# Will this change to a Trainium2 kernel pass its check?

The kernel runs 3 model parts in a row (beit, dsv2, gptneo) on the 8 cores of one Trainium2 chip. It is written with Tile and Bass and kept as a source tree under src/, which a build step joins into one file. The check builds it, runs it in the instruction-level simulator with the race detector on, and compares the outputs with a reference. The source before the change passes.

## The change

~~~diff
--- a/src/beit/attention.py
+++ b/src/beit/attention.py
@@ -26,6 +26,6 @@
     nc.tensor.wait_ge(s.dve, at[2])
     nc.tensor.wait_ge(s.act, at[1])
     at, left = attend(nc, arena, c, s, at, [512] * 8, scores, t.p, t.small[:, 8:40], (3, 7),
-                      lambda n: t.pt[:, n // 4, :, n % 4 * 128:n % 4 * 128 + 128], (0, 2, 4, 6), {0: (5, (2, 3)), 1: (8, (6, 7))}, mix, leave)
+                      lambda n: t.pt[:, n // 4, :, n % 4 * 128:n % 4 * 128 + 128], (0, 1, 2, 4, 5, 6), {0: (5, (2, 3)), 1: (8, (6, 7))}, mix, leave)
     return at
 
--- a/src/beit/loads.py
+++ b/src/beit/loads.py
@@ -11,5 +11,9 @@
     for name, w, key in (("wq", t.wq, "w_q"), ("wk", t.wk, "w_k"), ("wv", t.wv, "w_v"), ("wo", t.wo, "w_o"),
                          ("wup", t.wup, "w_up"), ("wdn", t.wdn, "w_down")):
         out["beit." + name] = (w[:], tiles(ins["beit_" + key][:, :]))
+    out |= {"beit.bob": (t.bob[:], ins["beit_b_o"][:].partition_broadcast(64)),
+            "beit.lsa": (t.lsa[:], ins["beit_ls_a"][:].partition_broadcast(64))}
     return out
+def own_rows(t, ins, pid):
+    return {"beit.xown": (t.xown[:], ins["beit_x"][bass.ds(pid * 64, 64), :])}
 
--- a/src/beit/norm_in.py
+++ b/src/beit/norm_in.py
@@ -1,8 +1,8 @@
 from concourse import mybir
-from src.common import consts
 from src.common.consts import first_column
 from src.common.order import NUMBER
 from src.common.sems import RING
+from src.common.warm import warm
 ALU = mybir.AluOpType
 ACT = mybir.ActivationFunctionType
 ON_ACT = (2, 3, 6, 7)
@@ -35,20 +35,16 @@
             turn = nc.tensor.transpose(out, t.h[:, i, k * 128:(k + 1) * 128], c.eye[:])
             if i == 3 and k % 2:
                 turn.then_inc(s.pe, 1)
-        if i == 2:
-            consts.turn_columns(nc, arena, c, s, "a", 7)
-    nc.vector.wait_ge(s.pe, 1)
-    consts.keep_columns(nc, arena, c, s, "a", 7)
-    nc.scalar.wait_ge(s.dve, 10)
-    nc.vector.wait_ge(s.dve, 10)
+        if i < 3:
+            warm(nc, arena, c, 6, 4)
     for k in range(8):
         src = arena.bank16(k // 2)[:, (k % 2) * 512:(k % 2 + 1) * 512]
         gain, bias = c.cols_a[:, g + k:g + k + 1], c.cols_a[:, b + k:b + k + 1]
         if k in ON_ACT:
-            nc.scalar.wait_ge(s.pe, 2 + k // 2)
+            nc.scalar.wait_ge(s.pe, 1 + k // 2)
             nc.scalar.activation(t.hT[:, k, :], src, ACT.Identity, bias=bias, scale=gain).then_inc(s.act, 1)
         else:
-            nc.vector.wait_ge(s.pe, 2 + k // 2)
+            nc.vector.wait_ge(s.pe, 1 + k // 2)
             nc.vector.tensor_scalar(t.hT[:, k, :], src, gain, bias, ALU.mult, ALU.add).then_inc(s.dve, 1)
-    return 5, 15, 14, 3
+    return 4, 15, 13, 3
 
--- a/src/beit/out_proj.py
+++ b/src/beit/out_proj.py
@@ -1,18 +1,13 @@
-import concourse.bass as bass
 from concourse import mybir
 from src.common.consts import first_column
 from src.common.order import NUMBER
 from src.common.sems import RING
 ALU = mybir.AluOpType
 ACT = mybir.ActivationFunctionType
-def load(nc, t, ins):
-    pid = nc.gpsimd.partition_id()
-    nc.gpsimd.dma_start(t.bob[:], ins["beit_b_o"][:].partition_broadcast(64))
-    nc.gpsimd.dma_start(t.lsa[:], ins["beit_ls_a"][:].partition_broadcast(64))
-    nc.gpsimd.dma_start(t.xown[:], ins["beit_x"][bass.ds(pid * 64, 64), :])
-    return pid
 def residual(nc, c, t, s):
     bd, ls = first_column("beit_b_down"), first_column("beit_ls_m")
+    for load in (NUMBER["beit.xown"], NUMBER["beit.bob"], NUMBER["beit.lsa"]):
+        nc.gpsimd.wait_ge(s.ring[load % RING], 16 * (load // RING + 1))
     nc.gpsimd.tensor_tensor(t.xres[:], t.bob[:], t.lsa[:], ALU.mult).then_inc(s.pool, 1)
     nc.gpsimd.wait_ge(s.pool, 1)
     nc.gpsimd.tensor_tensor(t.xres[:], t.xres[:], t.xown[:], ALU.add).then_inc(s.pool, 1)
--- a/src/beit/qkv.py
+++ b/src/beit/qkv.py
@@ -1,7 +1,7 @@
 from concourse import mybir
 from src.beit import config
 from src.beit.norm_in import ON_ACT
-from src.common.consts import first_column, keep_columns, turn_columns
+from src.common.consts import first_column
 from src.common.order import NUMBER
 from src.common.sems import RING
 ALU = mybir.AluOpType
@@ -35,8 +35,5 @@
     mm.then_inc(s.pe, 1)
     nc.scalar.wait_ge(s.pe, pe + 3)
     nc.scalar.copy(t.v[:, :, :], arena.bank(6).rearrange("p (r e) -> p r e", r=4)).then_inc(s.act, 1)
-    turn_columns(nc, arena, c, s, "b", 7)
-    nc.vector.wait_ge(s.pe, pe + 4)
-    keep_columns(nc, arena, c, s, "b", 7)
-    return pe + 4, act + 2, dve + 2, pool
+    return pe + 3, act + 2, dve + 1, pool
 
--- a/src/beit/stages.py
+++ b/src/beit/stages.py
@@ -1,31 +1,38 @@
 from src.beit import attention as mix
-from src.beit import finish, mlp, norm_in, out_proj, qkv
+from src.beit import finish, loads, mlp, norm_in, out_proj, qkv
 from src.common import consts
 from src.common.exchange import EVERY, gather, scatter
 from src.common.sems import settle
+from src.common.warm import warm
+from src.dsv2 import loads as dsv2_loads
 from src.dsv2 import weights
 def flat(x):
     return x[:].rearrange("p r k c -> p r (k c)")
 def start(k):
-    nc, c, t = k.nc, k.c, k.b
-    nc.scalar.preload_act_table_set("natural_log_exp_and_others")
-    consts.load_columns(nc, c, k.ins, "a", nc.scalar)
+    nc, c, s, t = k.nc, k.c, k.s, k.b
     done = {}
     with k.tc.tile_critical(name="loads_in", done=done):
         k.load(done, "beit.x0", "beit.hank1", [t.x, t.wq, t.wk, t.wv, t.hank])
-    consts.load_columns(nc, c, k.ins, "b", nc.sync)
+    consts.build(nc, c)
+    done = {}
+    with k.tc.tile_critical(name="columns", done=done):
+        nc.scalar.preload_act_table_set("natural_log_exp_and_others")
+        consts.load_columns(nc, c, s, k.ins)
+        at = consts.turn_columns(nc, k.arena, c, s)
+        done[(s.dve, at[2])] = [c.cols_a[:], c.cols_b[:]]
+        at = weights.diagonals(nc, c, k.d, s, at)
+        warm(nc, k.arena, c, 5, 12)
+        settle(done, s, at, [c.rows_a, c.rows_b, c.eye, c.ones, k.d.diag, *[k.arena.banks[i] for i in (5, 6, 7)]])
+    pid = nc.sync.partition_id()
+    k.loads |= loads.own_rows(t, k.ins, pid) | dsv2_loads.own_rows(k.d, k.ins, pid)
     done = {}
     with k.tc.tile_critical(name="loads_out", done=done):
-        k.load(done, "beit.wo", "dsv2.wkvr1", [t.wo, k.d.wqr, k.d.wkvr])
-    consts.build(nc, c)
+        k.load(done, "beit.xown", "dsv2.gates", [t.xown, t.bob, t.lsa, t.wo, k.d.wqr, k.d.wkvr, k.d.cs, k.d.kcs, k.d.gates])
 def residual(k):
-    nc, tc, c, s, t = k.nc, k.tc, k.c, k.s, k.b
-    pid = out_proj.load(nc, t, k.ins)
-    done = {}
-    with tc.tile_critical(name="beit_res", done=done):
-        at = out_proj.residual(nc, c, t, s)
+    c, s, t, done = k.c, k.s, k.b, {}
+    with k.tc.tile_critical(name="beit_res", done=done):
+        at = out_proj.residual(k.nc, c, t, s)
         settle(done, s, at, [t.xres, t.bob, t.lsa, t.xown, t.bls, c.cols_a])
-    return pid
 def attention(k):
     nc, tc, arena, c, s, t = k.nc, k.tc, k.arena, k.c, k.s, k.b
     done = {}
@@ -34,7 +41,7 @@
         at = qkv.run(nc, arena, c, t, s, at)
         at = mix.run(nc, arena, c, t, s, at)
         settle(done, s, at, [t.x, t.h, t.hT, t.stats, t.aggr, t.small, t.wq, t.wk, t.wv, t.qT, t.kT, t.v, t.p, t.pt, t.mixT, t.hank,
-                             c.eye, c.flip, c.rows_a, c.rows_b, c.cols_a, c.cols_b, c.eps6, *arena.banks])
+                             c.eye, c.flip, c.ones, c.cols_a, c.eps6, *arena.banks])
 def feed_forward(k):
     nc, tc, arena, c, s, t = k.nc, k.tc, k.arena, k.c, k.s, k.b
     land = [t.mixr, t.hall0, t.hall1, t.yall0, t.yall1, t.yall2, t.yall3]
@@ -43,7 +50,8 @@
         done = {}
         with tc.tile_critical(name="beit_out", done=done):
             nc.sync.wait_ge(s.pe, 1)
-            k.load(done, "dsv2.wkvr2", "beit.wup", [k.d.wkvr, t.wup])
+            k.load(done, "dsv2.wkvr2", "beit.wdn", [k.d.wkvr, t.wup, t.wdn])
+            warm(nc, arena, c, 4, 8)
             at = out_proj.project(nc, arena, t, s)
             at = weights.fold_query(nc, arena, c, k.d, s, at, range(4))
             at = out_proj.norm(nc, arena, c, t, s, at)
@@ -51,7 +59,7 @@
             done[(s.dve, at[2])] = [t.hs1[:]]
             at = out_proj.turn_residual(nc, arena, c, t, s, at)
             settle(done, s, at, [t.mixr, t.wo, t.lsa, t.xres, t.x1, t.stats, t.aggr, t.small, t.hn, t.x1bT, t.bls, k.d.diag, k.d.wqr, k.d.wqc,
-                                 c.eye, c.eye32, c.cols_a, c.eps6, *arena.banks])
+                                 c.eye, c.eye32, c.ones, c.cols_a, c.eps6, *arena.banks])
         for p in range(2):
             gather(cc, 1 + p, flat((t.hall0, t.hall1)[p]), (t.hs0, t.hs1)[p][:].rearrange("p k c -> p (k c)"))
         done = {}
@@ -64,7 +72,7 @@
         done = {}
         with tc.tile_critical(name="beit_mlp", done=done):
             nc.sync.wait_ge(s.pe, 1)
-            k.load(done, "beit.wdn", "dsv2.wo", [t.wdn, k.d.lift, k.d.wo])
+            k.load(done, "dsv2.lift", "dsv2.wg0", [k.d.lift, k.d.wo, k.d.wg])
             at = mlp.up(nc, arena, c, t, s)
             done[(s.pe, at[0])] = [t.wup[:], t.hall0[:], t.hall1[:]]
             at = mlp.down(nc, arena, t, s, at)
@@ -73,19 +81,20 @@
             settle(done, s, at, [t.wdn, t.hid, c.cols_a, *arena.banks])
         for p in range(4):
             scatter(cc, 3 + p, flat((t.yall0, t.yall1, t.yall2, t.yall3)[p]), flat((t.ysrc0, t.ysrc1, t.ysrc2, t.ysrc3)[p]))
-        nc.scalar.preload_act_table_set("natural_log_exp_and_others")
         done = {}
         with tc.tile_critical(name="beit_end", done=done):
+            nc.scalar.preload_act_table_set("natural_log_exp_and_others")
             at = finish.run(nc, arena, c, t, s)
             done[(s.dve, at[2] - 1)] = [t.h00[:]]
             settle(done, s, at, [t.yall0, t.yall1, t.yall2, t.yall3, t.y0T, t.x1bT, t.sq, t.rinv, t.h01, c.eye, c.ones, c.cols_a, c.eps6,
                                  *[arena.banks[i] for i in (1, 2, 4, 5, 6)]])
+def rows(k):
+    t, s, done = k.b, k.s, {}
+    with k.tc.tile_critical(name="beit_rows", done=done):
+        at = finish.natural(k.nc, k.arena, k.c, t, s)
+        settle(done, s, at, [t.y0T, t.y0, k.c.eye, k.arena.banks[3]])
 def output(k, cc, n):
-    nc, t, s = k.nc, k.b, k.s
-    done = {}
-    with k.tc.tile_critical(name="beit_rows", done=done):
-        at = finish.natural(nc, k.arena, k.c, t, s)
-        settle(done, s, at, [t.y0T, t.y0, k.c.eye, k.arena.banks[3]])
+    nc, t = k.nc, k.b
     gather(cc, n, k.rows0[:, :], t.y0[:], "R p c -> S (R p) c")
     nc.sync.dma_start(k.outs[0][:, :], k.rows0[:, :])
 
--- a/src/common/consts.py
+++ b/src/common/consts.py
@@ -40,17 +40,18 @@
     g.memset(c.eps5[:], 1e-5)
     g.memset(c.mask[:], 0.0)
     g.affine_select(c.mask[:], c.mask[:], [[-1, P]], ALU.is_ge, MASKED, base=0, channel_multiplier=1)
-def load_columns(nc, c, ins, group, engine):
-    rows, at = (c.rows_a if group == "a" else c.rows_b), 0
-    for key, n in COLUMNS[group]:
-        engine.dma_start(rows[at:at + n, :], ins[key][:].rearrange("(k p) -> k p", p=P))
-        at += n
-def turn_columns(nc, arena, c, s, group, bank):
-    n = sum(n for _, n in COLUMNS[group])
-    rows = c.rows_a if group == "a" else c.rows_b
-    nc.tensor.transpose(arena.bank16(bank)[:, 0:n], rows[0:n, :], c.eye[0:n, 0:n]).then_inc(s.pe, 1)
-def keep_columns(nc, arena, c, s, group, bank):
-    n = sum(n for _, n in COLUMNS[group])
-    cols = c.cols_a if group == "a" else c.cols_b
-    nc.vector.tensor_copy(cols[:, 0:n], arena.bank16(bank)[:, 0:n]).then_inc(s.dve, 1)
+def load_columns(nc, c, s, ins):
+    for group, rows, sem in (("a", c.rows_a, s.cols_a), ("b", c.rows_b, s.cols_b)):
+        at = 0
+        for key, n in COLUMNS[group]:
+            nc.scalar.dma_start(rows[at:at + n, :], ins[key][:].rearrange("(k p) -> k p", p=P)).then_inc(sem, 16)
+            at += n
+def turn_columns(nc, arena, c, s):
+    for i, (group, rows, cols, sem, bank) in enumerate((("a", c.rows_a, c.cols_a, s.cols_a, 7), ("b", c.rows_b, c.cols_b, s.cols_b, 6))):
+        n, out = sum(n for _, n in COLUMNS[group]), arena.bank16(bank)
+        nc.tensor.wait_ge(sem, 16 * len(COLUMNS[group]))
+        nc.tensor.transpose(out[:, 0:n], rows[0:n, :], c.eye[0:n, 0:n]).then_inc(s.pe, 1)
+        nc.vector.wait_ge(s.pe, i + 1)
+        nc.vector.tensor_copy(cols[:, 0:n], out[:, 0:n]).then_inc(s.dve, 1)
+    return 2, 0, 2, 0
 
--- a/src/common/order.py
+++ b/src/common/order.py
@@ -1,11 +1,12 @@
 ORDER = (
     "beit.x0", "beit.x1", "beit.x2", "beit.x3", "beit.wq", "beit.wk", "beit.wv", "beit.hank0", "beit.hank1",
-    "beit.wo", "dsv2.wqr", "dsv2.wkvr0", "dsv2.wkvr1",
-    "dsv2.wkvr2", "dsv2.wkvr3", "beit.wup",
-    "beit.wdn", "dsv2.lift", "dsv2.wo",
-    "gptneo.k0", "gptneo.k1", "dsv2.wg0", "dsv2.wu0",
+    "beit.xown", "beit.bob", "beit.lsa", "beit.wo", "dsv2.wqr", "dsv2.wkvr0", "dsv2.wkvr1",
+    "dsv2.cs0", "dsv2.cs1", "dsv2.cs2", "dsv2.cs3", "dsv2.kcs0", "dsv2.kcs1", "dsv2.kcs2", "dsv2.kcs3", "dsv2.gates",
+    "dsv2.wkvr2", "dsv2.wkvr3", "beit.wup", "beit.wdn",
+    "dsv2.lift", "dsv2.wo", "dsv2.wg0",
+    "gptneo.k0", "gptneo.k1", "dsv2.wu0",
     "dsv2.wg1", "dsv2.sg1", "dsv2.wu1", "dsv2.su1", "dsv2.wd0", "dsv2.wd1", "dsv2.wd2", "dsv2.wd3",
-    "gptneo.wq", "gptneo.wk", "gptneo.wv", "gptneo.v0", "gptneo.v1", "gptneo.wo",
+    "gptneo.wq", "gptneo.wk", "gptneo.wv", "gptneo.v0", "gptneo.v1", "gptneo.wo", "gptneo.bo",
 )
 NUMBER = {name: n for n, name in enumerate(ORDER)}
 
--- a/src/common/sems.py
+++ b/src/common/sems.py
@@ -2,6 +2,7 @@
 class Sems:
     def __init__(self, tc):
         self.pe, self.act, self.dve, self.pool, self.sp = (tc.alloc_semaphore(n) for n in ("pe", "act", "dve", "pool", "sp"))
+        self.cols_a, self.cols_b = tc.alloc_semaphore("cols_a"), tc.alloc_semaphore("cols_b")
         self.ring = [tc.alloc_semaphore(f"ring{i}") for i in range(RING)]
 def settle(done, s, at, tensors):
     for sem, value in zip((s.pe, s.act, s.dve, s.pool), at):
--- /dev/null
+++ b/src/common/warm.py
@@ -0,0 +1,4 @@
+def warm(nc, arena, c, bank, n):
+    for _ in range(n):
+        nc.tensor.matmul(arena.bank(bank), c.ones[:], c.eye[:].unsqueeze(1).broadcast_to([128, 4, 128]), start=True, stop=True)
+
--- a/src/dsv2/loads.py
+++ b/src/dsv2/loads.py
@@ -1,3 +1,4 @@
+import concourse.bass as bass
 from src.dsv2.config import SPLIT
 def tiles(ap):
     return ap.rearrange("(k p) n -> p k n", p=128)
@@ -18,5 +19,12 @@
     out["dsv2.wd1"] = (t.wd[0:64, 5, :], down[0, 640:704, :])
     out["dsv2.wd2"] = (t.wd[64:128, 5, :], shared[0:64, :])
     out["dsv2.wd3"] = (t.wd[0:112, 6, :], shared[64:176, :])
+    for q in range(4):
+        table = ins["dsv2_cos" if q < 2 else "dsv2_sin"]
+        out[f"dsv2.cs{q}"] = (t.cs[:, :, q * 32:(q + 1) * 32], table[:, :].rearrange("(i p) c -> p i c", p=128))
+    out["dsv2.gates"] = (t.gates[:, 0, :], ins["dsv2_gates"][:, 0].partition_broadcast(128))
     return out
+def own_rows(t, ins, pid):
+    own = bass.ds((pid * 64 + 256) % 384, 64)
+    return {f"dsv2.kcs{q}": (t.kcs[:, q * 32:(q + 1) * 32], ins["dsv2_cos" if q < 2 else "dsv2_sin"][own, :]) for q in range(4)}
 
--- a/src/dsv2/stages.py
+++ b/src/dsv2/stages.py
@@ -2,16 +2,12 @@
 from src.beit import stages as beit
 from src.common.exchange import EVERY, gather, scatter
 from src.common.sems import settle
+from src.common.warm import warm
 from src.dsv2 import attention as mix
 from src.dsv2 import config, down as out_sums, experts as hidden, finish as total, latents, lift, out_proj, query, weights
 from src.gptneo import stages as gptneo
 def start(k):
     nc, c, s, t = k.nc, k.c, k.s, k.d
-    weights.load_tables(nc, t, k.ins)
-    done = {}
-    with k.tc.tile_critical(name="dsv2_diag", done=done):
-        at = weights.diagonals(nc, c, t, s)
-        settle(done, s, at, [t.diag, c.eye, c.cols_b])
     done = {}
     with k.tc.tile_critical(name="dsv2_tables", done=done):
         at = weights.tables(nc, k.arena, c, t, s, config.SCALE)
@@ -19,50 +15,54 @@
 def attention(k):
     nc, tc, arena, c, s, t, b = k.nc, k.tc, k.arena, k.c, k.s, k.d, k.b
     land = [t.hT0, t.hT1, t.resid, t.lat, t.mix0, t.mix1]
-    with tc.collective(replica_groups=EVERY, shared_outs=[x[:] for x in land] + [k.rows0[:, :]], sems=7) as cc:
+    with tc.collective(replica_groups=EVERY, shared_outs=[x[:] for x in land], sems=6) as cc:
         for n, (dst, src) in enumerate(((t.hT0, b.h00), (t.hT1, b.h01))):
             gather(cc, n, beit.flat(dst), src[:].rearrange("p k c -> p (k c)"))
         scatter(cc, 2, beit.flat(t.resid), b.y0T[:].rearrange("p d (s k) c -> p (d s) (k c)", k=2))
         done = {}
         with tc.tile_critical(name="dsv2_entry", done=done):
             at = latents.project(nc, arena, c, t, s, (b.h00, b.h01))
+            warm(nc, arena, c, 6, 6)
             query.first_half(nc, arena, t)
             at = latents.turn(nc, arena, c, t, s, at)
             done[(s.dve, at[2])] = [t.lsrc[:]]
             at = query.second_half(nc, arena, t, s, at)
             settle(done, s, at, [b.h00, b.h01, t.wkvc, t.wqc, t.latn, t.ktmp, t.krot, t.kcs, t.small, t.hT0, t.hT1, t.qn, t.qr, t.qtab,
-                                 c.eye, c.cols_b, c.eps6, *[arena.banks[i] for i in (0, 1, 2, 3, 4, 5, 7)]])
+                                 c.eye, c.ones, c.cols_b, c.eps6, *arena.banks])
         gather(cc, 3, beit.flat(t.lat), t.lsrc[:].rearrange("p k c -> p (k c)"))
-        beit.output(k, cc, 6)
+        beit.rows(k)
         done = {}
         with tc.tile_critical(name="dsv2_mix", done=done):
             nc.sync.wait_ge(s.pe, 1)
-            k.load(done, "gptneo.k0", "dsv2.wu0", [k.g.kp, t.wg, t.wu])
+            k.load(done, "gptneo.k0", "dsv2.wu0", [k.g.kp, t.wu])
+            warm(nc, arena, c, 0, 10)
             at = lift.run(nc, arena, t, s)
             at, first = mix.run(nc, arena, c, t, s, at)
             done[(s.act, first)] = [t.mixs0[:]]
             settle(done, s, at, [t.lat, t.latv, t.lift, t.kn, t.v, t.qn, t.qr, t.p, t.pt, t.small, t.mixs1, t.resid, t.residg,
-                                 c.eye, c.mask, c.cols_b, *arena.banks])
+                                 c.eye, c.ones, c.mask, c.cols_b, *arena.banks])
         for h, (dst, src) in enumerate(((t.mix0, t.mixs0), (t.mix1, t.mixs1))):
             gather(cc, 4 + h, dst[:], src[:])
 def experts(k):
     nc, tc, arena, c, s, t = k.nc, k.tc, k.arena, k.c, k.s, k.d
-    with tc.collective(replica_groups=EVERY, shared_outs=[x[:] for x in (t.xg0, t.xg1, t.ssall, t.x2all)], sems=4) as cc:
+    with tc.collective(replica_groups=EVERY, shared_outs=[x[:] for x in (t.xg0, t.xg1, t.ssall, t.x2all)] + [k.rows0[:, :]], sems=5) as cc:
         done = {}
         with tc.tile_critical(name="dsv2_out", done=done):
+            warm(nc, arena, c, 3, 14)
             at = out_proj.run(nc, arena, c, t, s)
             done.update({(s.dve, 1): [t.xgs0[:]], (s.dve, 4): [t.xgs1[:]], (s.dve, 5): [t.x2T[:]]})
-            settle(done, s, at, [t.wo, t.mix0, t.mix1, t.resid, t.residg, t.x2T, t.sq, t.ssrow, c.ones, c.cols_b,
-                                 *[arena.banks[i] for i in (0, 1, 2)]])
+            settle(done, s, at, [t.wo, t.mix0, t.mix1, t.resid, t.residg, t.x2T, t.sq, t.ssrow, c.ones, c.eye, c.cols_b,
+                                 *[arena.banks[i] for i in (0, 1, 2, 3)]])
         gather(cc, 0, t.xg0[:], t.xgs0[:])
         gather(cc, 1, t.xg1[:], t.xgs1[:])
         gather(cc, 2, t.ssall[:], t.ssrow[:], "R p c -> S (R p) c")
         gather(cc, 3, t.x2all[:], t.x2T[:, :, 368:384], "R p m c -> S p R m c")
+        beit.output(k, cc, 4)
     gptneo.keys(k)
     done = {}
     with tc.tile_critical(name="dsv2_up", done=done):
         nc.sync.wait_ge(s.pe, 1)
-        k.load(done, "dsv2.wg1", "gptneo.wo", [t.wg, t.wu, t.wd, k.g.wq, k.g.wk, k.g.wv, k.g.vp, k.g.wo])
+        k.load(done, "dsv2.wg1", "gptneo.bo", [t.wg, t.wu, t.wd, k.g.wq, k.g.wk, k.g.wv, k.g.vp, k.g.wo, k.g.bo])
         at = hidden.up(nc, arena, c, t, s)
         settle(done, s, at, [t.xg0, t.xg1, t.wg, t.wu, t.ssall, t.rst, t.rstg, t.gates, t.t1, t.t2, t.sil, t.hid, c.ones32, c.eps6,
                              *[arena.banks[i] for i in range(5)]])
@@ -79,20 +79,22 @@
         at = out_sums.last_tokens(nc, arena, t, s)
         settle(done, s, at, [t.hid, t.wd, t.y16s, *[arena.banks[i] for i in (4, 5, 6, 7)]])
     gather(cc, 0, t.y16all[:], t.y16s[:], "R p c -> S (R p) c")
-def down(k, cc, m):
+def down(k, m, receivers):
     nc, arena, s, t = k.nc, k.arena, k.s, k.d
     done = {}
     with k.tc.tile_critical(name=f"dsv2_down{m}", done=done):
-        at = out_sums.piece(nc, arena, t, s, m, range(8))
+        at = out_sums.piece(nc, arena, t, s, m, receivers)
         settle(done, s, at, [t.hid, t.wd, (t.ysrc0, t.ysrc1)[m], *[arena.banks[i] for i in range(4)]])
+def spread(k, cc, m):
+    t = k.d
     scatter(cc, 1 + m, (t.yall0, t.yall1)[m][:], (t.ysrc0, t.ysrc1)[m][:])
-def finish(k, cc):
+def finish(k, m):
     nc, arena, s, t = k.nc, k.arena, k.s, k.d
-    for m in range(2):
-        done = {}
-        with k.tc.tile_critical(name=f"dsv2_end{m}", done=done):
-            at = total.run(nc, arena, k.c, t, s, m)
-            settle(done, s, at, [(t.yall0, t.yall1)[m], t.x2T, t.y1T, t.y1n, k.c.eye, arena.banks[4 + m], arena.banks[6 + m]])
-    gather(cc, 3, k.rows1[:, :].rearrange("(a p) c -> p a c", p=128), t.y1n[:], "R p a c -> S p a (R c)")
-    nc.sync.dma_start(k.outs[1][:, :], k.rows1[:, :])
+    done = {}
+    with k.tc.tile_critical(name=f"dsv2_end{m}", done=done):
+        at = total.run(nc, arena, k.c, t, s, m)
+        settle(done, s, at, [(t.yall0, t.yall1)[m], t.x2T, t.y1T, t.y1n, k.c.eye, arena.banks[4 + m], arena.banks[6 + m]])
+def output(k, cc):
+    gather(cc, 3, k.rows1[:, :].rearrange("(a p) c -> p a c", p=128), k.d.y1n[:], "R p a c -> S p a (R c)")
+    k.nc.sync.dma_start(k.outs[1][:, :], k.rows1[:, :])
 
--- a/src/dsv2/weights.py
+++ b/src/dsv2/weights.py
@@ -1,24 +1,17 @@
-import concourse.bass as bass
 from concourse import mybir
 from src.common.consts import first_column
 from src.common.order import NUMBER
 from src.common.sems import RING
 ALU = mybir.AluOpType
 ACT = mybir.ActivationFunctionType
-def load_tables(nc, t, ins):
-    pid = nc.sync.partition_id()
-    own = bass.ds((pid * 64 + 256) % 384, 64)
-    for q in range(4):
-        src = ins["dsv2_cos" if q < 2 else "dsv2_sin"]
-        nc.sync.dma_start(t.cs[:, :, q * 32:(q + 1) * 32], src[:, :].rearrange("(i p) c -> p i c", p=128))
-        nc.sync.dma_start(t.kcs[:, q * 32:(q + 1) * 32], src[own, :])
-    nc.sync.dma_start(t.gates[:, 0, :], ins["dsv2_gates"][:, 0].partition_broadcast(128))
-def diagonals(nc, c, t, s):
+def diagonals(nc, c, t, s, at):
+    pe, act, dve, pool = at
     g = first_column("dsv2_g_a")
+    nc.vector.wait_ge(s.dve, dve)
     for k in range(16):
-        d = nc.gpsimd.tensor_scalar(t.diag[:, k, :], c.eye[:], c.cols_b[:, g + k:g + k + 1], None, ALU.mult)
-    d.then_inc(s.pool, 1)
-    return 0, 0, 0, 1
+        d = nc.vector.tensor_scalar(t.diag[:, k, :], c.eye[:], c.cols_b[:, g + k:g + k + 1], None, ALU.mult)
+    d.then_inc(s.dve, 1)
+    return pe, act, dve + 1, pool
 def fold_query(nc, arena, c, t, s, at, tiles):
     pe, act, dve, pool = at
     load = NUMBER["dsv2.wqr"]
@@ -57,6 +50,9 @@
     nc.gpsimd.tensor_copy(w[:, :, :, 224:256], w[:, :, :, 128:160]).then_inc(s.pool, 1)
     return pe, act, dve, pool + 1
 def tables(nc, arena, c, t, s, scale):
+    for name in ("cs0", "cs1", "cs2", "cs3", "kcs0", "kcs1", "kcs2", "kcs3", "gates"):
+        load = NUMBER["dsv2." + name]
+        nc.gpsimd.wait_ge(s.ring[load % RING], 16 * (load // RING + 1))
     nc.gpsimd.tensor_scalar(t.cs[:, :, 64:96], t.cs[:, :, 64:96], -1.0, None, ALU.mult).then_inc(s.pool, 1)
     nc.gpsimd.tensor_scalar(t.kcs[:, 64:96], t.kcs[:, 64:96], -1.0, None, ALU.mult)
     nc.gpsimd.tensor_copy(t.gates[0:64, 1, :], t.gates[0:64, 0, :]).then_inc(s.pool, 1)
--- a/src/gptneo/loads.py
+++ b/src/gptneo/loads.py
@@ -7,5 +7,6 @@
             out[f"gptneo.{name}{h}"] = (w[:, h, :, :], ins[key][:, h, :, :].rearrange("b s e -> s b e"))
     for name, w in (("wq", t.wq), ("wk", t.wk), ("wv", t.wv), ("wo", t.wo)):
         out["gptneo." + name] = (w[:], tiles(ins["gptneo_w_" + name[1]][:, :]))
+    out["gptneo.bo"] = (t.bo[:], ins["gptneo_b_o"][:].partition_broadcast(16))
     return out
 
--- a/src/gptneo/stages.py
+++ b/src/gptneo/stages.py
@@ -14,28 +14,33 @@
     with k.tc.tile_critical(name="gptneo_keys", done=done):
         at = weights.turn_keys(nc, arena, c, t, s)
         settle(done, s, at, [t.kp, c.eye, arena.banks[5], arena.banks[6]])
-def projections(k, pid):
+def normed(k):
     nc, tc, arena, c, s, t = k.nc, k.tc, k.arena, k.c, k.s, k.g
-    nc.gpsimd.dma_start(t.bo[:], k.ins["gptneo_b_o"][:].partition_broadcast(16))
     done = {}
     with tc.tile_critical(name="gptneo_norm", done=done):
+        nc.scalar.preload_act_table_set("natural_log_exp_and_others")
         at = norm.gathered(nc, arena, t, k.d, s)
         at = norm.run(nc, arena, c, t, s, at)
         settle(done, s, at, [k.d.y16all, k.d.x2all, t.sel, t.xT, t.sums, t.cen, t.sq, t.hT, c.ones32, c.cols_b, c.eps5,
                              *[arena.banks[i] for i in (4, 5, 6)]])
     done = {}
     with tc.tile_critical(name="gptneo_own", done=done):
-        at = out_proj.own_residual(nc, t, s, pid)
+        at = out_proj.own_residual(nc, t, s, k.pid)
         settle(done, s, at, [t.xT, t.xr])
+def projections(k):
+    nc, tc, arena, s, t = k.nc, k.tc, k.arena, k.s, k.g
+    done = {}
+    with tc.tile_critical(name="gptneo_qkv", done=done):
+        at = qkv.run(nc, arena, t, s)
+        settle(done, s, at, [t.wq, t.wk, t.wv, t.hT, t.qf, t.qb, t.prod, t.vn, *[arena.banks[i] for i in (4, 5, 6)]])
 def attention(k, cc):
     nc, tc, arena, c, s, t = k.nc, k.tc, k.arena, k.c, k.s, k.g
     done = {}
     with tc.tile_critical(name="gptneo_mix", done=done):
-        at = qkv.run(nc, arena, t, s)
-        at = mix.scores(nc, arena, c, t, s, at)
+        at = mix.scores(nc, arena, c, t, s, (0, 0, 0, 0))
         at = mix.softmax(nc, arena, c, t, s, at)
         at = mix.mix(nc, arena, c, t, s, at)
-        settle(done, s, at, [t.wq, t.wk, t.wv, t.hT, t.qf, t.qb, t.prod, t.vn, t.kp, t.vp, t.sT, t.small, t.p, t.diag, t.pT, t.mix,
+        settle(done, s, at, [t.qb, t.prod, t.vn, t.kp, t.vp, t.sT, t.small, t.p, t.diag, t.pT, t.mix,
                              c.eye, c.eye32, c.ones32, *[arena.banks[i] for i in (4, 5, 6, 7)]])
     gather(cc, 4, t.mixall[:], t.mix[:])
 def output(k, cc):
--- a/src/schedule.py
+++ b/src/schedule.py
@@ -16,6 +16,7 @@
         self.arena = Arena(tc.nc)
         self.c = Names(self.arena, consts.TABLE)
         self.s = Sems(tc)
+        self.pid = tc.nc.gpsimd.partition_id()
         self.b = Names(self.arena, beit_plan.TABLE)
         self.d = Names(self.arena, dsv2_plan.TABLE)
         self.g = Names(self.arena, gptneo_plan.TABLE)
@@ -29,7 +30,7 @@
     k = Kernel(tc, ins, outs)
     beit.start(k)
     beit.attention(k)
-    pid = beit.residual(k)
+    beit.residual(k)
     dsv2.start(k)
     gptneo.start(k)
     beit.feed_forward(k)
@@ -37,10 +38,16 @@
     dsv2.experts(k)
     with dsv2.sums(k) as cc:
         dsv2.last_tokens(k, cc)
-        dsv2.down(k, cc, 0)
-        gptneo.projections(k, pid)
-        dsv2.down(k, cc, 1)
+        dsv2.down(k, 0, range(8))
+        dsv2.spread(k, cc, 0)
+        gptneo.normed(k)
+        dsv2.down(k, 1, range(4))
+        gptneo.projections(k)
+        dsv2.finish(k, 0)
+        dsv2.down(k, 1, range(4, 8))
+        dsv2.spread(k, cc, 1)
         gptneo.attention(k, cc)
-        dsv2.finish(k, cc)
+        dsv2.finish(k, 1)
+        dsv2.output(k, cc)
         gptneo.output(k, cc)
 
~~~

## Review

Nothing has been read yet beyond the change itself, which moves loads onto the ring semaphores, adds warm matmuls and splits two critical sections. Which files make up src, so that semaphores and loads can be located?

~~~text
$ wc -l src/*
    1 src/NAME
   30 src/beit/attention.py
    8 src/beit/config.py
   48 src/beit/finish.py
   14 src/beit/loads.py
   38 src/beit/mlp.py
   53 src/beit/norm_in.py
   76 src/beit/out_proj.py
   50 src/beit/plan.py
   41 src/beit/qkv.py
   90 src/beit/stages.py
  206 src/build.py
   36 src/common/arena.py
   55 src/common/consts.py
    8 src/common/exchange.py
   11 src/common/norms.py
   10 src/common/order.py
    9 src/common/sems.py
   76 src/common/softmax.py
    9 src/common/stream.py
   31 src/dsv2/attention.py
    9 src/dsv2/config.py
   35 src/dsv2/down.py
   51 src/dsv2/experts.py
   17 src/dsv2/finish.py
   42 src/dsv2/latents.py
   26 src/dsv2/lift.py
   21 src/dsv2/loads.py
   31 src/dsv2/out_proj.py
   61 src/dsv2/plan.py
   22 src/dsv2/query.py
   97 src/dsv2/stages.py
   71 src/dsv2/weights.py
   63 src/gptneo/attention.py
    4 src/gptneo/config.py
   10 src/gptneo/loads.py
   47 src/gptneo/norm.py
   20 src/gptneo/out_proj.py
   30 src/gptneo/plan.py
   24 src/gptneo/qkv.py
   48 src/gptneo/stages.py
   28 src/gptneo/weights.py
    6 src/main.py
   45 src/schedule.py
   13 src/shards.py
 1721 total
~~~

The list gave 45 entries, with src/common/sems.py, src/common/stream.py, src/common/order.py and src/schedule.py as the load machinery. How are ring semaphores counted, and which engine issues loads?

~~~text
$ grep -rnE . src/common/stream.py
1:from src.common.order import NUMBER, ORDER
2:from src.common.sems import RING
3:def issue(nc, s, loads, first, last):
4:    for n in range(NUMBER[first], NUMBER[last] + 1):
5:        dst, src = loads[ORDER[n]]
6:        if n >= RING:
7:            nc.sync.wait_ge(s.ring[n % RING], 16 * (n // RING))
8:        nc.sync.dma_start(dst, src).then_inc(s.ring[n % RING], 16)
9:    nc.sync.nop().then_inc(s.sp, 1)
~~~

Stream showed nc.sync issuing the loads, with a wait on the same ring slot at 16 times n // RING. Open hazards: bo read without a ring wait, counts in norm_in, attend, piece and scores, ring slots. Does gptneo/out_proj.py wait on a ring slot for bo?

~~~text
$ cat -n src/gptneo/out_proj.py | sed -n '1,20p'
1	import concourse.bass as bass
2	from concourse import mybir
3	from src.common.order import NUMBER
4	from src.common.sems import RING
5	ALU = mybir.AluOpType
6	def own_residual(nc, t, s, pid):
7	    nc.gpsimd.tensor_copy(t.xr[:], t.xT[:, bass.ds(pid * 2, 2), :]).then_inc(s.pool, 1)
8	    return 0, 0, 0, 1
9	def run(nc, arena, c, t, s):
10	    out = arena.bank(5, 256, rows=16)
11	    load = NUMBER["gptneo.wo"]
12	    nc.tensor.wait_ge(s.ring[load % RING], 16 * (load // RING + 1))
13	    for k in range(16):
14	        mm = nc.tensor.matmul(out, t.mixall[:, k // 2, (k % 2) * 16:(k % 2) * 16 + 16], t.wo[:, k, :], start=k == 0, stop=k == 15)
15	        for m in range(2 if k == 0 else 0):
16	            nc.tensor.matmul(out[:, m * 128:(m + 1) * 128], t.xr[:, m, :], c.eye[:], start=False, stop=False)
17	    mm.then_inc(s.pe, 1)
18	    nc.vector.wait_ge(s.pe, 1)
19	    nc.vector.tensor_tensor(t.o[:], out, t.bo[:], ALU.add).then_inc(s.dve, 1)
20	    return 1, 0, 1, 0
~~~

The attend call gets a longer tuple (0, 1, 2, 4, 5, 6), whose meaning sits in src/common/softmax.py. Does it name the copies of one engine, and do the waits and counts follow from the tuple or assume a fixed split?

~~~text
$ cat -n src/common/softmax.py | sed -n '1,76p'
1	from concourse import mybir
2	ALU = mybir.AluOpType
3	ACT = mybir.ActivationFunctionType
4	AX = mybir.AxisListType
5	def attend(nc, arena, c, s, at, widths, scores, p, m, turned, dst, on_act, after, mix, leave):
6	    pe, act, dve, pool = at
7	    count = len(widths)
8	    of_scores, of_exp, evac, left, due = {}, {}, {}, {}, []
9	    for n in range(3):
10	        scores(n)
11	        pe += 1
12	        of_scores[n] = pe
13	    for n in range(-1, count + 1):
14	        if n + 1 < count:
15	            sb, pn, k = arena.bank((n + 1) % 3, widths[n + 1]), p[:, (n + 1) % 3, 0:widths[n + 1]], 4 * n + 4
16	            nc.vector.wait_ge(s.pe, of_scores[n + 1])
17	            nc.vector.tensor_reduce(m[:, k:k + 1], sb, AX.X, ALU.max, negate=True).then_inc(s.dve, 1)
18	            dve += 1
19	            nc.scalar.wait_ge(s.dve, dve)
20	            nc.scalar.activation(pn, sb, ACT.Exp, bias=m[:, k:k + 1], scale=1.0, accum_out=m[:, k + 1:k + 2]).then_inc(s.act, 1)
21	            act += 1
22	            of_exp[n + 1] = act
23	        if 0 <= n < count:
24	            pn, k, w = p[:, n % 3, 0:widths[n]], 4 * n, widths[n]
25	            nc.vector.wait_ge(s.act, of_exp[n])
26	            nc.vector.reciprocal(m[:, k + 2:k + 3], m[:, k + 1:k + 2]).then_inc(s.dve, 1)
27	            nc.vector.wait_ge(s.dve, dve + 1)
28	            nc.vector.tensor_scalar(pn, pn, m[:, k + 2:k + 3], None, ALU.mult).then_inc(s.dve, 1)
29	            dve += 2
30	            nc.tensor.wait_ge(s.dve, dve)
31	            if n >= 2:
32	                nc.tensor.wait_ge(*evac[n - 2])
33	            tp = arena.bank16(turned[n % 2])
34	            for r in range(w // 128):
35	                turn = nc.tensor.transpose(tp[:, r * 128:(r + 1) * 128], pn[:, r * 128:(r + 1) * 128], c.eye[:])
36	            turn.then_inc(s.pe, 1)
37	            pe += 1
38	            of_turn = pe
39	            if n + 3 < count:
40	                scores(n + 3)
41	                pe += 1
42	                of_scores[n + 3] = pe
43	        for h, ready in due:
44	            nc.scalar.wait_ge(s.pe, ready)
45	            leave(h)
46	            act += 1
47	            left[h] = act
48	        due = []
49	        if n >= 1:
50	            w = widths[n - 1]
51	            src = arena.bank16(turned[(n - 1) % 2])[:, 0:w].rearrange("p (r t) -> p r t", t=128)
52	            if n - 1 in on_act:
53	                nc.scalar.wait_ge(s.pe, before_turn)
54	                nc.scalar.copy(dst(n - 1), src).then_inc(s.act, 1)
55	                act += 1
56	                evac[n - 1] = (s.act, act)
57	            else:
58	                nc.vector.wait_ge(s.pe, before_turn)
59	                nc.vector.tensor_copy(dst(n - 1), src).then_inc(s.dve, 1)
60	                dve += 1
61	                evac[n - 1] = (s.dve, dve)
62	        if n >= 0:
63	            before_turn = of_turn
64	        for h, (last, tiles) in after.items():
65	            if n == last:
66	                for i in tiles:
67	                    nc.tensor.wait_ge(*evac[i])
68	                mix(h)
69	                pe += 1
70	                due.append((h, pe))
71	    for h, ready in due:
72	        nc.scalar.wait_ge(s.pe, ready)
73	        leave(h)
74	        act += 1
75	        left[h] = act
76	    return (pe, act, dve, pool), left
~~~

The count in norm_in drops by one on pe and one on dve. Do the fixed numbers in src/beit/norm_in.py before the changed lines add up to pe 4, act 15, dve 13 and pool 3 after the change?

~~~text
$ cat -n src/beit/norm_in.py | sed -n '1,53p'
1	from concourse import mybir
2	from src.common import consts
3	from src.common.consts import first_column
4	from src.common.order import NUMBER
5	from src.common.sems import RING
6	ALU = mybir.AluOpType
7	ACT = mybir.ActivationFunctionType
8	ON_ACT = (2, 3, 6, 7)
9	def run(nc, arena, c, t, s):
10	    g, b = first_column("beit_g_a"), first_column("beit_b_a")
11	    for i in range(4):
12	        mean, rstd, shift = t.aggr[:, i, 0:1], t.small[:, i:i + 1], t.small[:, 4 + i:5 + i]
13	        load = NUMBER[f"beit.x{i}"]
14	        nc.vector.wait_ge(s.ring[load % RING], 16 * (load // RING + 1))
15	        nc.vector.bn_stats(t.stats[:, i, 0, :], t.x[:, i, 0:512])
16	        nc.vector.bn_stats(t.stats[:, i, 1, :], t.x[:, i, 512:1024]).then_inc(s.dve, 1)
17	        nc.vector.wait_ge(s.dve, 2 * i + 1)
18	        nc.vector.bn_aggr(t.aggr[:, i, :], t.stats[:, i, :, :]).then_inc(s.dve, 1)
19	        nc.scalar.wait_ge(s.dve, 2 * i + 2)
20	        nc.scalar.activation(rstd, t.aggr[:, i, 1:2], ACT.Ln, bias=c.eps6[:]).then_inc(s.act, 1)
21	        nc.scalar.wait_ge(s.act, 3 * i + 1)
22	        nc.scalar.activation(rstd, rstd, ACT.Exp, scale=-0.5).then_inc(s.act, 1)
23	        if i < 3:
24	            nc.gpsimd.wait_ge(s.act, 3 * i + 2)
25	            nc.gpsimd.tensor_scalar(shift, mean, rstd, -1.0, ALU.mult, ALU.mult).then_inc(s.pool, 1)
26	            nc.scalar.wait_ge(s.pool, i + 1)
27	            nc.scalar.activation(t.h[:, i, :], t.x[:, i, :], ACT.Identity, bias=shift, scale=rstd).then_inc(s.act, 1)
28	            nc.tensor.wait_ge(s.act, 3 * i + 3)
29	        else:
30	            nc.vector.wait_ge(s.act, 11)
31	            nc.vector.tensor_scalar(t.h[:, i, :], t.x[:, i, :], mean, rstd, ALU.subtract, ALU.mult).then_inc(s.dve, 1)
32	            nc.tensor.wait_ge(s.dve, 9)
33	        for k in range(8):
34	            out = arena.bank16(k // 2)[:, (k % 2) * 512 + i * 128:(k % 2) * 512 + (i + 1) * 128]
35	            turn = nc.tensor.transpose(out, t.h[:, i, k * 128:(k + 1) * 128], c.eye[:])
36	            if i == 3 and k % 2:
37	                turn.then_inc(s.pe, 1)
38	        if i == 2:
39	            consts.turn_columns(nc, arena, c, s, "a", 7)
40	    nc.vector.wait_ge(s.pe, 1)
41	    consts.keep_columns(nc, arena, c, s, "a", 7)
42	    nc.scalar.wait_ge(s.dve, 10)
43	    nc.vector.wait_ge(s.dve, 10)
44	    for k in range(8):
45	        src = arena.bank16(k // 2)[:, (k % 2) * 512:(k % 2 + 1) * 512]
46	        gain, bias = c.cols_a[:, g + k:g + k + 1], c.cols_a[:, b + k:b + k + 1]
47	        if k in ON_ACT:
48	            nc.scalar.wait_ge(s.pe, 2 + k // 2)
49	            nc.scalar.activation(t.hT[:, k, :], src, ACT.Identity, bias=bias, scale=gain).then_inc(s.act, 1)
50	        else:
51	            nc.vector.wait_ge(s.pe, 2 + k // 2)
52	            nc.vector.tensor_scalar(t.hT[:, k, :], src, gain, bias, ALU.mult, ALU.add).then_inc(s.dve, 1)
53	    return 5, 15, 14, 3
~~~

gptneo/out_proj.py line 12 waits for gptneo.wo and line 19 reads bo on vector after s.pe only, so bo is a suspect; attend lines 52 to 61 and norm_in counts 4, 15, 13, 3 follow from the lines. Which lines in src wait on a ring slot, for which loads?

~~~text
$ grep -rnE 'NUMBER\[|RING *=|s\.ring|\.bo\b|sems=' src
src/gptneo/stages.py:19:    nc.gpsimd.dma_start(t.bo[:], k.ins["gptneo_b_o"][:].partition_broadcast(16))
src/gptneo/stages.py:46:        settle(done, s, at, [t.mixall, t.wo, t.xr, t.bo, t.o, k.c.eye, arena.banks[5]])
src/gptneo/plan.py:9:    "gptneo.bo": ("attn", 24576, [16, 256], BF16),
src/gptneo/attention.py:46:    for load in (NUMBER["gptneo.v0"], NUMBER["gptneo.v1"]):
src/gptneo/attention.py:47:        nc.tensor.wait_ge(s.ring[load % RING], 16 * (load // RING + 1))
src/gptneo/weights.py:10:            load = NUMBER[f"gptneo.k{h}"]
src/gptneo/weights.py:11:            nc.tensor.wait_ge(s.ring[load % RING], 16 * (load // RING + 1))
src/gptneo/out_proj.py:11:    load = NUMBER["gptneo.wo"]
src/gptneo/out_proj.py:12:    nc.tensor.wait_ge(s.ring[load % RING], 16 * (load // RING + 1))
src/gptneo/out_proj.py:19:    nc.vector.tensor_tensor(t.o[:], out, t.bo[:], ALU.add).then_inc(s.dve, 1)
src/gptneo/qkv.py:9:        load = NUMBER["gptneo." + name]
src/gptneo/qkv.py:10:        nc.tensor.wait_ge(s.ring[load % RING], 16 * (load // RING + 1))
src/common/stream.py:4:    for n in range(NUMBER[first], NUMBER[last] + 1):
src/common/stream.py:7:            nc.sync.wait_ge(s.ring[n % RING], 16 * (n // RING))
src/common/stream.py:8:        nc.sync.dma_start(dst, src).then_inc(s.ring[n % RING], 16)
src/common/sems.py:1:RING = 24
src/beit/stages.py:41:    with tc.collective(replica_groups=EVERY, shared_outs=[x[:] for x in land], sems=7) as cc:
src/beit/norm_in.py:13:        load = NUMBER[f"beit.x{i}"]
src/beit/norm_in.py:14:        nc.vector.wait_ge(s.ring[load % RING], 16 * (load // RING + 1))
src/beit/mlp.py:9:    load = NUMBER["beit.wup"]
src/beit/mlp.py:10:    nc.tensor.wait_ge(s.ring[load % RING], 16 * (load // RING + 1))
src/beit/mlp.py:24:    load = NUMBER["beit.wdn"]
src/beit/mlp.py:25:    nc.tensor.wait_ge(s.ring[load % RING], 16 * (load // RING + 1))
src/beit/attention.py:9:    for n in (NUMBER["beit.hank0"], NUMBER["beit.hank1"]):
src/beit/attention.py:10:        nc.tensor.wait_ge(s.ring[n % RING], 16 * (n // RING + 1))
src/beit/out_proj.py:22:    load = NUMBER["beit.wo"]
src/beit/out_proj.py:23:    nc.tensor.wait_ge(s.ring[load % RING], 16 * (load // RING + 1))
src/beit/qkv.py:17:    for n in (NUMBER["beit.wq"], NUMBER["beit.wk"]):
src/beit/qkv.py:18:        nc.tensor.wait_ge(s.ring[n % RING], 16 * (n // RING + 1))
src/beit/qkv.py:31:    load = NUMBER["beit.wv"]
src/beit/qkv.py:32:    nc.tensor.wait_ge(s.ring[load % RING], 16 * (load // RING + 1))
src/dsv2/stages.py:22:    with tc.collective(replica_groups=EVERY, shared_outs=[x[:] for x in land] + [k.rows0[:, :]], sems=7) as cc:
src/dsv2/stages.py:50:    with tc.collective(replica_groups=EVERY, shared_outs=[x[:] for x in (t.xg0, t.xg1, t.ssall, t.x2all)], sems=4) as cc:
src/dsv2/stages.py:73:    with k.tc.collective(replica_groups=EVERY, shared_outs=[x[:] for x in land] + [k.rows1[:, :]], sems=7) as cc:
src/dsv2/down.py:7:            load = NUMBER["dsv2." + part]
src/dsv2/down.py:8:            nc.tensor.wait_ge(s.ring[load % RING], 16 * (load // RING + 1))
src/dsv2/experts.py:10:        load = NUMBER["dsv2." + part]
src/dsv2/experts.py:11:        nc.tensor.wait_ge(s.ring[load % RING], 16 * (load // RING + 1))
src/dsv2/lift.py:6:    load = NUMBER["dsv2.lift"]
src/dsv2/lift.py:7:    nc.tensor.wait_ge(s.ring[load % RING], 16 * (load // RING + 1))
(46 lines in all)
~~~

The ring waits decide whether bo is covered; what done with s.sp means decides whether Tile itself waits for a DMA. The docs may state the rule for DMAs inside a critical section. Which pages speak of tile_critical, its done map, or the race detector's view of a DMA?

~~~text
$ grep -rnE 'tile_critical|done=|race detector' docs
(library or docs, not printed)
~~~

RING is 24 and no listed line waits on a ring slot for gptneo.bo, load 49, slot 1; docs page 02-tile.md lines 86 and 118 to 160 came up on critical sections and unwaited DMAs. What does done promise there, and does a reader of a listed tile wait for the DMA itself?

~~~text
$ cat -n docs/trainium-docs/programming-models/02-tile.md | sed -n '112,172p'
(library or docs, not printed)
~~~

The docs page makes the kernel answer for the values in done; where a DMA of the body signals a semaphore that done does not list, it asks the kernel to wait for that DMA in the body. The split of dsv2.down into two receiver ranges depends on src/dsv2/down.py. Does piece choose banks and counts by receiver index or by position?

~~~text
$ cat -n src/dsv2/down.py | sed -n '1,35p'
1	from src.common.order import NUMBER
2	from src.common.sems import RING
3	from src.dsv2.config import HID_TILES
4	def last_tokens(nc, arena, t, s):
5	    for kk, n in enumerate(HID_TILES):
6	        for part in {0: ("wd0",), 5: ("wd1", "wd2"), 6: ("wd3",)}.get(kk, ()):
7	            load = NUMBER["dsv2." + part]
8	            nc.tensor.wait_ge(s.ring[load % RING], 16 * (load // RING + 1))
9	        for q in range(4):
10	            mm = nc.tensor.matmul(arena.bank(4 + q, rows=16), t.hid[0:n, kk, 368:384], t.wd[0:n, kk, q * 512:(q + 1) * 512],
11	                                  start=kk == 0, stop=kk == 6)
12	            if kk == 6:
13	                mm.then_inc(s.pe, 1)
14	    for q in range(4):
15	        engine = (nc.vector, nc.scalar)[q % 2]
16	        engine.wait_ge(s.pe, q + 1)
17	        copy = nc.scalar.copy if q % 2 else nc.vector.tensor_copy
18	        copy(t.y16s[:, q * 512:(q + 1) * 512], arena.bank(4 + q, rows=16)).then_inc((s.dve, s.act)[q % 2], 1)
19	    return 4, 2, 2, 0
20	def piece(nc, arena, t, s, m, receivers):
21	    ysrc = (t.ysrc0, t.ysrc1)[m]
22	    for i, r in enumerate(receivers):
23	        out = arena.bank(i % 4, 384)
24	        if i >= 4:
25	            nc.tensor.wait_ge((s.dve, s.act)[i % 2], i // 2 - 1)
26	        at = (2 * r + m) * 128
27	        for kk, n in enumerate(HID_TILES):
28	            mm = nc.tensor.matmul(out, t.wd[0:n, kk, at:at + 128], t.hid[0:n, kk, :], start=kk == 0, stop=kk == 6)
29	        mm.then_inc(s.pe, 1)
30	        engine = (nc.vector, nc.scalar)[i % 2]
31	        engine.wait_ge(s.pe, i + 1)
32	        copy = nc.scalar.copy if i % 2 else nc.vector.tensor_copy
33	        copy(ysrc[:, r, :], out).then_inc((s.dve, s.act)[i % 2], 1)
34	    n = len(receivers)
35	    return n, n // 2, (n + 1) // 2, 0
~~~

The piece function decides the split of down; gptneo's attention is now in its own section starting from counts (0, 0, 0, 0). Do scores, softmax and mix in src/gptneo/attention.py wait relative to the given counts, or on absolute counts that qkv used to reach?

~~~text
$ cat -n src/gptneo/attention.py | sed -n '1,63p'
1	from concourse import mybir
2	from src.common.order import NUMBER
3	from src.common.sems import RING
4	ALU = mybir.AluOpType
5	ACT = mybir.ActivationFunctionType
6	AX = mybir.AxisListType
7	def scores(nc, arena, c, t, s, at):
8	    pe, act, dve, pool = at
9	    new, sT, sc = arena.bank(7, 1, rows=32), arena.bank(4, 32), arena.bank(6, 128, rows=32)
10	    nc.tensor.wait_ge(s.dve, dve)
11	    for n in range(32):
12	        mm = nc.tensor.matmul(sT[:, n:n + 1], t.kp[:, n // 16, n % 16, :], t.qb[:, n:n + 1], start=True, stop=True)
13	    mm.then_inc(s.pe, 1)
14	    nc.tensor.matmul(new, t.prod[:], c.ones32[:, 0:1], start=True, stop=True).then_inc(s.pe, 1)
15	    nc.vector.wait_ge(s.pe, pe + 1)
16	    nc.vector.tensor_copy(t.sT[:], sT).then_inc(s.dve, 1)
17	    nc.tensor.wait_ge(s.dve, dve + 1)
18	    nc.tensor.wait_ge(s.act, act)
19	    nc.tensor.transpose(sc, t.sT[:], c.eye32[:]).then_inc(s.pe, 1)
20	    return pe + 3, act, dve + 1, pool
21	def softmax(nc, arena, c, t, s, at):
22	    pe, act, dve, pool = at
23	    new, sc, m = arena.bank(7, 1, rows=32), arena.bank(6, 128, rows=32), t.small[:]
24	    nc.vector.wait_ge(s.pe, pe)
25	    nc.vector.tensor_reduce(m[:, 0:1], sc, AX.X, ALU.max).then_inc(s.dve, 1)
26	    nc.vector.wait_ge(s.dve, dve + 1)
27	    nc.vector.tensor_tensor(m[:, 1:2], new, m[:, 0:1], ALU.max).then_inc(s.dve, 1)
28	    nc.vector.wait_ge(s.dve, dve + 2)
29	    nc.vector.tensor_scalar(m[:, 2:3], m[:, 1:2], -1.0, None, ALU.mult).then_inc(s.dve, 1)
30	    nc.scalar.wait_ge(s.dve, dve + 3)
31	    nc.scalar.activation(m[:, 4:5], new, ACT.Exp, bias=m[:, 2:3])
32	    nc.scalar.activation(t.p[:], sc, ACT.Exp, bias=m[:, 2:3], accum_out=m[:, 3:4]).then_inc(s.act, 1)
33	    nc.vector.wait_ge(s.act, act + 1)
34	    nc.vector.tensor_tensor(m[:, 5:6], m[:, 3:4], m[:, 4:5], ALU.add).then_inc(s.dve, 1)
35	    nc.vector.wait_ge(s.dve, dve + 4)
36	    nc.vector.reciprocal(m[:, 6:7], m[:, 5:6]).then_inc(s.dve, 1)
37	    nc.vector.wait_ge(s.dve, dve + 5)
38	    nc.vector.tensor_scalar(t.p[:], t.p[:], m[:, 6:7], None, ALU.mult).then_inc(s.dve, 1)
39	    nc.vector.tensor_tensor(m[:, 7:8], m[:, 4:5], m[:, 6:7], ALU.mult).then_inc(s.dve, 1)
40	    nc.vector.wait_ge(s.dve, dve + 7)
41	    nc.vector.tensor_scalar(t.diag[:], c.eye32[0:32, 0:32], m[:, 7:8], None, ALU.mult).then_inc(s.dve, 1)
42	    return pe, act + 1, dve + 8, pool
43	def mix(nc, arena, c, t, s, at):
44	    pe, act, dve, pool = at
45	    tp, share, out = arena.bank16(4)[:, 0:32], arena.bank(5, 32), arena.bank(7, 32)
46	    for load in (NUMBER["gptneo.v0"], NUMBER["gptneo.v1"]):
47	        nc.tensor.wait_ge(s.ring[load % RING], 16 * (load // RING + 1))
48	    nc.tensor.wait_ge(s.dve, dve - 2)
49	    nc.tensor.transpose(tp, t.p[:], c.eye[0:32, 0:32]).then_inc(s.pe, 1)
50	    nc.vector.wait_ge(s.pe, pe + 1)
51	    nc.vector.tensor_copy(t.pT[:], tp).then_inc(s.dve, 1)
52	    nc.tensor.wait_ge(s.dve, dve)
53	    nc.tensor.matmul(share, c.ones32[0:32, :], t.diag[:], start=True, stop=True).then_inc(s.pe, 1)
54	    nc.tensor.wait_ge(s.dve, dve + 1)
55	    for n in range(32):
56	        mm = nc.tensor.matmul(out[:, n:n + 1], t.vp[:, n // 16, n % 16, :], t.pT[:, n:n + 1], start=True, stop=True)
57	    mm.then_inc(s.pe, 1)
58	    nc.vector.wait_ge(s.pe, pe + 2)
59	    nc.vector.tensor_tensor(t.vn[:], share, t.vn[:], ALU.mult).then_inc(s.dve, 1)
60	    nc.vector.wait_ge(s.pe, pe + 3)
61	    nc.vector.wait_ge(s.dve, dve + 2)
62	    nc.vector.tensor_tensor(t.mix[:], out, t.vn[:], ALU.add).then_inc(s.dve, 1)
63	    return pe + 3, act, dve + 3, pool
~~~

piece counts by position, scores and mix from the counts given, so both splits hold. kcs and gates are read in later sections without a ring wait of their own. Does the dsv2_tables section list kcs, cs and gates, so that its pool counts carry the load waits to later readers?

~~~text
$ cat -n src/dsv2/stages.py | sed -n '9,88p'
9	    nc, c, s, t = k.nc, k.c, k.s, k.d
10	    weights.load_tables(nc, t, k.ins)
11	    done = {}
12	    with k.tc.tile_critical(name="dsv2_diag", done=done):
13	        at = weights.diagonals(nc, c, t, s)
14	        settle(done, s, at, [t.diag, c.eye, c.cols_b])
15	    done = {}
16	    with k.tc.tile_critical(name="dsv2_tables", done=done):
17	        at = weights.tables(nc, k.arena, c, t, s, config.SCALE)
18	        settle(done, s, at, [t.cs, t.kcs, t.gates, t.qtab, c.eye, k.arena.banks[7]])
19	def attention(k):
20	    nc, tc, arena, c, s, t, b = k.nc, k.tc, k.arena, k.c, k.s, k.d, k.b
21	    land = [t.hT0, t.hT1, t.resid, t.lat, t.mix0, t.mix1]
22	    with tc.collective(replica_groups=EVERY, shared_outs=[x[:] for x in land] + [k.rows0[:, :]], sems=7) as cc:
23	        for n, (dst, src) in enumerate(((t.hT0, b.h00), (t.hT1, b.h01))):
24	            gather(cc, n, beit.flat(dst), src[:].rearrange("p k c -> p (k c)"))
25	        scatter(cc, 2, beit.flat(t.resid), b.y0T[:].rearrange("p d (s k) c -> p (d s) (k c)", k=2))
26	        done = {}
27	        with tc.tile_critical(name="dsv2_entry", done=done):
28	            at = latents.project(nc, arena, c, t, s, (b.h00, b.h01))
29	            query.first_half(nc, arena, t)
30	            at = latents.turn(nc, arena, c, t, s, at)
31	            done[(s.dve, at[2])] = [t.lsrc[:]]
32	            at = query.second_half(nc, arena, t, s, at)
33	            settle(done, s, at, [b.h00, b.h01, t.wkvc, t.wqc, t.latn, t.ktmp, t.krot, t.kcs, t.small, t.hT0, t.hT1, t.qn, t.qr, t.qtab,
34	                                 c.eye, c.cols_b, c.eps6, *[arena.banks[i] for i in (0, 1, 2, 3, 4, 5, 7)]])
35	        gather(cc, 3, beit.flat(t.lat), t.lsrc[:].rearrange("p k c -> p (k c)"))
36	        beit.output(k, cc, 6)
37	        done = {}
38	        with tc.tile_critical(name="dsv2_mix", done=done):
39	            nc.sync.wait_ge(s.pe, 1)
40	            k.load(done, "gptneo.k0", "dsv2.wu0", [k.g.kp, t.wg, t.wu])
41	            at = lift.run(nc, arena, t, s)
42	            at, first = mix.run(nc, arena, c, t, s, at)
43	            done[(s.act, first)] = [t.mixs0[:]]
44	            settle(done, s, at, [t.lat, t.latv, t.lift, t.kn, t.v, t.qn, t.qr, t.p, t.pt, t.small, t.mixs1, t.resid, t.residg,
45	                                 c.eye, c.mask, c.cols_b, *arena.banks])
46	        for h, (dst, src) in enumerate(((t.mix0, t.mixs0), (t.mix1, t.mixs1))):
47	            gather(cc, 4 + h, dst[:], src[:])
48	def experts(k):
49	    nc, tc, arena, c, s, t = k.nc, k.tc, k.arena, k.c, k.s, k.d
50	    with tc.collective(replica_groups=EVERY, shared_outs=[x[:] for x in (t.xg0, t.xg1, t.ssall, t.x2all)], sems=4) as cc:
51	        done = {}
52	        with tc.tile_critical(name="dsv2_out", done=done):
53	            at = out_proj.run(nc, arena, c, t, s)
54	            done.update({(s.dve, 1): [t.xgs0[:]], (s.dve, 4): [t.xgs1[:]], (s.dve, 5): [t.x2T[:]]})
55	            settle(done, s, at, [t.wo, t.mix0, t.mix1, t.resid, t.residg, t.x2T, t.sq, t.ssrow, c.ones, c.cols_b,
56	                                 *[arena.banks[i] for i in (0, 1, 2)]])
57	        gather(cc, 0, t.xg0[:], t.xgs0[:])
58	        gather(cc, 1, t.xg1[:], t.xgs1[:])
59	        gather(cc, 2, t.ssall[:], t.ssrow[:], "R p c -> S (R p) c")
60	        gather(cc, 3, t.x2all[:], t.x2T[:, :, 368:384], "R p m c -> S p R m c")
61	    gptneo.keys(k)
62	    done = {}
63	    with tc.tile_critical(name="dsv2_up", done=done):
64	        nc.sync.wait_ge(s.pe, 1)
65	        k.load(done, "dsv2.wg1", "gptneo.wo", [t.wg, t.wu, t.wd, k.g.wq, k.g.wk, k.g.wv, k.g.vp, k.g.wo])
66	        at = hidden.up(nc, arena, c, t, s)
67	        settle(done, s, at, [t.xg0, t.xg1, t.wg, t.wu, t.ssall, t.rst, t.rstg, t.gates, t.t1, t.t2, t.sil, t.hid, c.ones32, c.eps6,
68	                             *[arena.banks[i] for i in range(5)]])
69	@contextmanager
70	def sums(k):
71	    t, g = k.d, k.g
72	    land = [t.yall0, t.yall1, t.y16all, g.mixall, g.oall]
73	    with k.tc.collective(replica_groups=EVERY, shared_outs=[x[:] for x in land] + [k.rows1[:, :]], sems=7) as cc:
74	        yield cc
75	def last_tokens(k, cc):
76	    nc, arena, s, t = k.nc, k.arena, k.s, k.d
77	    done = {}
78	    with k.tc.tile_critical(name="dsv2_last", done=done):
79	        at = out_sums.last_tokens(nc, arena, t, s)
80	        settle(done, s, at, [t.hid, t.wd, t.y16s, *[arena.banks[i] for i in (4, 5, 6, 7)]])
81	    gather(cc, 0, t.y16all[:], t.y16s[:], "R p c -> S (R p) c")
82	def down(k, cc, m):
83	    nc, arena, s, t = k.nc, k.arena, k.s, k.d
84	    done = {}
85	    with k.tc.tile_critical(name=f"dsv2_down{m}", done=done):
86	        at = out_sums.piece(nc, arena, t, s, m, range(8))
87	        settle(done, s, at, [t.hid, t.wd, (t.ysrc0, t.ysrc1)[m], *[arena.banks[i] for i in range(4)]])
88	    scatter(cc, 1 + m, (t.yall0, t.yall1)[m][:], (t.ysrc0, t.ysrc1)[m][:])
~~~

dsv2_tables lists cs, kcs and gates. The wait for gptneo.bo is still missing: does the check report that read?

## Verdict

1. The change moves gptneo.bo from a gpsimd DMA outside any section, which Tile tracked, to load 49 in dsv2_up. stream.py lines 8 and 9 increment ring slot 49 % 24 = 1, then s.sp after issue, so done names bo finished before its data lands.
2. Its reader, gptneo/out_proj.py line 19, waits for s.pe; tensor waits for gptneo.wo, load 48, slot 0 (lines 11 and 12). No ring wait in the printed lines names bo, the diff adds none, and no later load waits on slot 1. This risk weighs most: DMA write against vector read.
3. xown, bob and lsa gain waits in residual; cs, kcs and gates gain them in tables, whose section lists cs, kcs and gates.
4. Norm counts close: pe 4, act 11 + 4 = 15, dve 9 + 4 = 13.
5. In attend, evac follows on_act, and waits on tiles 2, 3, 6 and 7 cover both engines.
6. piece counts by position, and gptneo scores and mix count relatively, so both splits hold.
7. Still open, weighed lower: the preload inside sections, the broadcast operand of warm, and the unread query and fold lines.

Forecast: data race.

## The check

~~~text
tile_stack_beit_dsv2_gptneo.py: 43 modules, 1574 lines
E   concourse.bass_interp.WorkerRaceCondition: Worker process crashed during simulation: 1 (exit code 1), 3 (exit code 1), 7 (exit code 1)
E   Worker 1 raised bass_rust.RaceCondition: Single-core race (core 0)
E   READ(timed_kernel/gptneo.bo_219) without proper synchronization with prior op WRITE(timed_kernel/gptneo.bo_219) that updates ring1 to 48, but this READ only waited on ring1 >= 32. The prior op is SDMA packets on HWDGE queue of SP (qSPDynamicHW) engines 0,1,2,3,4,5,6,7,8,9,10,11,12,13,14,15 (#49 on engine 0).
E   Prior Instruction I-1680 :  SP DMACopy wait:S[ring1]>=32 out=[dt.bfloat16@timed_kernel/gptneo.bo_219_set:[[256, 16], [1, 256]]] in=[dt.bfloat16@gptneo_b_o_set:[[0, 16], [1, 256]]] queue=qSPDynamicHW mode=Copy oob_is_err=True cce_op=AluOpType.bypass single_packet=False ant_dge_precooked=True  update:S[ring1]+=16 layer=timed_kernel
E   Current Instruction I-2553 : DVE TensorTensor wait:S[DMAHOSTGEN0_88]>=112 out=[dt.bfloat16@timed_kernel/gptneo.o_238_set:[[256, 16], [1, 256]]] in=[dt.float32@bank5_set:[[512, 16], [1, 256]], dt.bfloat16@timed_kernel/gptneo.bo_219_set:[[256, 16], [1, 256]]] op=AluOpType.add  update:S[dve]++1 layer=timed_kernel
E   Prior WRITE AP: PhysicalAccessPattern(ap=[[256, 16], [1, 256]], offset=0, dtype=dt.bfloat16, dynamic_ap_info=None, memref='timed_kernel/gptneo.bo_219', memsetref='timed_kernel/gptneo.bo_219_set', shape_register=None, bass_ap=None)
E   Current READ AP: PhysicalAccessPattern(ap=[[256, 16], [1, 256]], offset=0, dtype=dt.bfloat16, dynamic_ap_info=None, memref='timed_kernel/gptneo.bo_219', memsetref='timed_kernel/gptneo.bo_219_set', shape_register=None, bass_ap=None)
E   Shadow view of prior WRITE:1395
E   Shadow view of current READ:1395
E   Prior Instruction Traceback:
E     File "test_sim_stack_beit_dsv2_gptneo.py", line 1161, in test_tile_stack_beit_dsv2_gptneo
E       _rtest()
E     File "test_sim_stack_beit_dsv2_gptneo.py", line 867, in test_tile_stack_beit_dsv2_gptneo
E       _ret = tile_stack_beit_dsv2_gptneo_kernel(tc, ins, outs)
E     File "src/main.py:6, in tile_stack_beit_dsv2_gptneo_kernel
E       schedule__run(tc, ins, outs)
E     File "src/schedule.py:38, in schedule__run
E       dsv2_stages__experts(k)
E     File "src/dsv2/stages.py:65, in dsv2_stages__experts
E       k.load(done, "dsv2.wg1", "gptneo.bo", [t.wg, t.wu, t.wd, k.g.wq, k.g.wk, k.g.wv, k.g.vp, k.g.wo, k.g.bo])
E     File "src/schedule.py:27, in load
E       common_stream__issue(self.nc, self.s, self.loads, first, last)
E     File "src/common/stream.py:8, in common_stream__issue
E       nc.sync.dma_start(dst, src).then_inc(s.ring[n % common_sems__RING], 16)
E   Current Instruction Traceback:
E     File "test_sim_stack_beit_dsv2_gptneo.py", line 1161, in test_tile_stack_beit_dsv2_gptneo
E       _rtest()
E     File "test_sim_stack_beit_dsv2_gptneo.py", line 867, in test_tile_stack_beit_dsv2_gptneo
E       _ret = tile_stack_beit_dsv2_gptneo_kernel(tc, ins, outs)
E     File "src/main.py:6, in tile_stack_beit_dsv2_gptneo_kernel
E       schedule__run(tc, ins, outs)
E     File "src/schedule.py:52, in schedule__run
E       gptneo_stages__output(k, cc)
E     File "src/gptneo/stages.py:50, in gptneo_stages__output
E       at = gptneo_out_proj__run(nc, arena, k.c, t, s)
E     File "src/gptneo/out_proj.py:19, in gptneo_out_proj__run
E       nc.vector.tensor_tensor(t.o[:], out, t.bo[:], gptneo_out_proj__ALU.add).then_inc(s.dve, 1)
E   caused by RuntimeError: in instruction I-2553: OpDebugInfo(OpDebugInfoData { op_name: None, tensorizer_id: None, filename: Some("tile_stack_beit_dsv2_gptneo.py"), lineno: Some(1130), bass_funcname: Some("gptneo_out_proj__run"), kernel_name: Some("test_tile_stack_beit_dsv2_gptneo:timed_kernel"), 
E   (The other workers' errors are in this exception's `raised`, and on stderr.)
1 failed
~~~

## Finding the cause

The check answered that the read of bo is reported: worker 1 raises RaceCondition on vector against the SP DMA that takes ring1 from 32 to 48. Does a vector wait on the slot of gptneo.bo before line 19 clear this message, and does any other message follow?

RaceCondition on core 0 names the vector read of gptneo.bo in src/gptneo/out_proj.py line 19 and the prior SP DMA from src/common/stream.py line 8. Load 49 falls in slot 49 % 24 = 1, and its completion takes ring1 to 16 * (49 // 24 + 1) = 48; the read had waited for ring1 >= 32 at most. The change sets this off by taking bo out of a gpsimd DMA that Tile tracked and appending it to k.load(done, "dsv2.wg1", "gptneo.bo", ...) in src/dsv2/stages.py line 65. There done lists bo under s.sp, which rises when the DMA has been issued, not when the data has landed. Lines 11 and 12 of out_proj.py hold tensor for gptneo.wo, load 48 in slot 0, which proves nothing about load 49.

~~~diff
--- a/src/gptneo/out_proj.py
+++ b/src/gptneo/out_proj.py
@@ -15,6 +15,8 @@
         for m in range(2 if k == 0 else 0):
             nc.tensor.matmul(out[:, m * 128:(m + 1) * 128], t.xr[:, m, :], c.eye[:], start=False, stop=False)
     mm.then_inc(s.pe, 1)
+    load = NUMBER["gptneo.bo"]
+    nc.vector.wait_ge(s.ring[load % RING], 16 * (load // RING + 1))
     nc.vector.wait_ge(s.pe, 1)
     nc.vector.tensor_tensor(t.o[:], out, t.bo[:], ALU.add).then_inc(s.dve, 1)
     return 1, 0, 1, 0
~~~

The kernel likely passes: vector waits for ring1 >= 48 before it adds bo, load 49 is the last in ORDER and is issued in dsv2_up ahead of this section, so the wait can be met, and the early load stays. A further fault hidden behind this first report is possible but less likely.

~~~text
tile_stack_beit_dsv2_gptneo.py: 43 modules, 1576 lines
Relative error of output 0 in the simulator: 3.505e-03
Relative error of output 1 in the simulator: 6.065e-03
Relative error of output 2 in the simulator: 6.448e-03
1 passed
~~~

## Why

The change moves gptneo.bo from a gpsimd DMA outside any critical section to load 49 of the nc.sync stream, issued in the dsv2_up section. In src/common/stream.py, line 8 ties that DMA to ring slot 1, 49 % 24, while line 9 raises s.sp by a separate nop. In src/gptneo/out_proj.py of the failing version, tensor waits for gptneo.wo in slot 0, and vector reads bo after waiting for s.pe. RaceCondition names this pair: the read had waited for ring1 >= 32, and the write updates ring1 to 48. With a vector wait on the slot of gptneo.bo as the sole further edit, the check passed.

In these versions the read of bo held with its DMA outside any critical section or with a vector wait on the ring slot of that load, and failed with neither.

Read before the verdict: src/gptneo/out_proj.py:1-20, src/common/softmax.py:1-76, src/beit/norm_in.py:1-53, docs/trainium-docs/programming-models/02-tile.md:112-172, src/dsv2/down.py:1-35, src/gptneo/attention.py:1-63, src/dsv2/stages.py:9-88.
